# Will this change to a Trainium2 kernel pass its check?

The kernel runs 3 model parts in a row (pythia, phi, minicpm) on the 8 cores of one Trainium2 chip. It is written with Tile and Bass and kept as a source tree under src/, which a build step joins into one file. The check builds it, runs it in the instruction-level simulator with the race detector on, and compares the outputs with a reference. The source before the change passes.

## The change

~~~diff
--- a/src/common/exchange.py
+++ b/src/common/exchange.py
@@ -102,9 +102,9 @@
 def scatter_columns(exchange, name, recv, mine, arrive=True, after=None):
     exchange.broadcast(name, [(recv, mine)], after=after, rearrange="R p S n -> S p R n")
     return exchange.arrive(name, recv) if arrive else None
-def scatter_rows(exchange, name, recv, mine, each, after=None):
+def scatter_rows(exchange, name, recv, mine, each, after=None, arrive=True):
     exchange.broadcast(name, [(recv, mine)], after=after, rearrange="R (S i) f -> S (R i) f", sizes={"i": each})
-    return exchange.arrive(name, recv)
+    return exchange.arrive(name, recv) if arrive else None
 def gather_rows(exchange, name, recv, mine):
     exchange.broadcast(name, [(recv, mine)], repeat="R p f -> S (R p) f")
     return exchange.arrive(name, recv)
--- a/src/minicpm/mix.py
+++ b/src/minicpm/mix.py
@@ -52,8 +52,7 @@
     return [env.whole(name, 0)[:], env.whole(name, 1)[:, 0:P]]
 def run(env, beside, behind_mix, behind_x2):
     apply_w_uv(env)
-    send_mix(env)
-    behind_mix()
+    behind_mix(send_mix(env))
     load_tables(env, "silu")
     beside()
     clear_gate_slots(env)
--- a/src/phi/down.py
+++ b/src/phi/down.py
@@ -2,11 +2,10 @@
 from src.common.base import ALU, AX
 from src.common.evacuate import add, copy
 from src.common.partials import sum_cores
-from src.common.pipeline import copied
 from src.common.vectors import add_to_residual
 from src.common.weave import Woven
 from src.phi.attention import mix_values, transpose_p, turn_mix
-from src.phi.config import BEFORE, BEHIND, CHUNKS, CW, JT, LATE, N_CORES, NL, P, PARTS, REST, RUNS, SHARED, TOKS, TT, TW
+from src.phi.config import BEFORE, BEHIND, CHUNKS, CW, D, JT, LATE, N_CORES, NL, P, PARTS, REST, RUNS, SHARED, TOKS, TW
 from src.phi.exchanges import scatter_head, scatter_tokens, send_rows
 def part_of(c):
     return next((part, c - c0) for part, (c0, c1) in PARTS.items() if c0 <= c < c1)
@@ -34,6 +33,7 @@
     acc = [env.bank("sums0", [P, CW]) for _ in range(CHUNKS)]
     steps = [(j, c) for j in range(JT) for c in range(CHUNKS)]
     mlp = Woven([lambda j=j, c=c: hidden_products(env, acc[c][:], 0, c, j, j + 1, first=0) for j, c in steps]).run
+    prepare_residual(env, 0)
     mlp(8)
     transpose_p(env, 0)
     mlp(3)
@@ -42,23 +42,21 @@
     mix_values(env, 0)
     mlp(2)
     mix_values(env, 1)
-    prepare_residual(env)
-    env.rank(env.dve)
+    prepare_residual(env, 1)
     mlp(5)
     turn_mix(env, 0)
     mlp(4)
     turn_mix(env, 1)
     mlp()
-    partial = env.numbered("partial", 0)
     for c0, c1 in SHARED:
         rest_products(env, 0, [(acc[c][:], c) for c in range(c0, c1)], start=False)
         for c in range(c0, c1):
             mix_products(env, acc[c][:], 0, c, stop=True)
-            copy(env.dve if c % 2 else env.act, chunk(partial, c), acc[c][:])
-    add_residual(env, 0, env.dve)
-    scatter_head(env, partial)
-def chunk(tile, c):
-    return tile[:, c * CW : (c + 1) * CW]
+            take(env, 0, c, acc[c][:])
+    scatter_head(env, env.numbered("partial", 0))
+def take(env, tt, c, acc):
+    out = env.numbered("partial", tt)[:, c * CW : (c + 1) * CW]
+    return add(env.dve, out, acc, out)
 def second_tile(env, c0, c1, banks=None):
     tt, chunks, (part, _) = 1, range(c0, c1), part_of(c0)
     partial, banks = env.numbered("partial", 1), banks or [env.bank("sums1", [P, CW]) for _ in chunks]
@@ -69,13 +67,14 @@
                 rest_products(env, tt, [(bank[:], c) for bank, c in zip(banks, chunks)], start=True)
             mix_products(env, acc, tt, c)
             return hidden_products(env, acc, tt, c, 0, JT, last=JT - 1)
-        return copied(env, fill, acc, chunk(partial, c), [banks[n]])
+        return fill, lambda: [take(env, tt, c, acc)], [banks[n]]
     steps = [step(n) for n in range(len(chunks))]
     read = [env.hid, env.numbered("mixT", tt), *weights(env, part)]
-    env.pipeline.run(steps, len(steps), [env.act], [partial], name=f"phi_down_{c0}", read=read)
-def prepare_residual(env):
-    for tt in range(TT):
-        add_to_residual(env, env.total[tt][:], env.xres[:, tt, :], env.bsum[:])
+    env.pipeline.run(steps, len(steps), [env.dve], [partial], name=f"phi_down_{c0}", read=read)
+def prepare_residual(env, tt):
+    partial = env.numbered("partial", tt)
+    env.pool.memset(partial[:], 0.0)
+    add_to_residual(env, partial[:, bass.ds(env.rank(env.pool) * NL, NL)], env.xres[:, tt, :], env.bsum[:])
 def sum_head(env):
     sum_cores(env.dve, env.head[:], env.recvh[:], None, env.two[:], env.exchange.arrivals_only)
 def fold_matrices(env):
@@ -104,13 +103,11 @@
     second_tile(env, *BEFORE[1])
 def run_behind(env, bank, accs):
     second_tile(env, *BEHIND, [bank])
-    finish_tile(env, 0, accs, env.dve)
+    finish_tile(env, 0, accs, env.act)
 def run_late(env, bank):
     second_tile(env, *LATE, [bank])
-    add_residual(env, 1, env.pool)
-def add_residual(env, tt, engine):
-    own = env.numbered("partial", tt)[:, bass.ds(env.rank(engine) * NL, NL)]
-    add(engine, own, own, env.numbered("total", tt)[:])
-def send_second_tile(env):
-    scatter_tokens(env, 1)
+def send_second_tile(env, mixed):
+    scatter_tokens(env, 1, columns=slice(0, LATE[0] * CW), after=mixed, arrive=False)
+def send_last_chunk(env):
+    scatter_tokens(env, 1, columns=slice(LATE[0] * CW, D))
 
--- a/src/phi/exchanges.py
+++ b/src/phi/exchanges.py
@@ -1,6 +1,6 @@
 from src.common.exchange import scatter_columns, scatter_rows
 from src.common.handover import Rows
-from src.phi.config import FROM, N_CORES, P, RUNS, TOKS, TT
+from src.phi.config import D, FROM, N_CORES, P, RUNS, TOKS, TT
 NAMES = ("head", *(f"{what}{tt}" for what in ("sum", "out") for tt in range(TT)), "next")
 def buffers(env):
     env.rows = [Rows(env, f"rows{tt}", tt * P + first, P - first) for tt, first in enumerate(FROM)]
@@ -8,10 +8,12 @@
 def scatter_head(env, partial):
     mine = partial[0 : env.recvh.shape[0]].rearrange("p (r n) -> p r n", r=N_CORES)
     scatter_columns(env.exchange, "head", env.recvh[:], mine)
-def scatter_tokens(env, tt, after=None):
+def scatter_tokens(env, tt, columns=slice(0, D), after=None, arrive=True):
     rows = TOKS[tt] * N_CORES
     recv, partial = env.recv[0:rows], env.numbered("partial", tt)[P - rows : P]
-    scatter_rows(env.exchange, f"sum{tt}", recv, partial, TOKS[tt], after=after)
+    scatter_rows(env.exchange, f"sum{tt}", recv[:, columns], partial[:, columns], TOKS[tt], after=after, arrive=False)
+    if arrive:
+        env.exchange.arrive(f"sum{tt}", recv)
 def send_rows(env, tt):
     rows, mine = env.rows[tt], env.numbered("mine", tt)
     parts = [mine[32 * g : 32 * g + TOKS[tt], :] for g in range(RUNS)]
--- a/src/phi/plan.py
+++ b/src/phi/plan.py
@@ -63,9 +63,7 @@
     hold(DOWN, SUMMED, mixT1=[P, 3, P]),
     hold(DOWN, DOWN, F32, inverse=[P, TT, HL]),
     hold(DOWN, TRAVEL, late=True, partial0=[P, D]),
-    hold(LAST, STORED, late=True, partial1=[P, D]),
-    hold(DOWN, DOWN, F32, total0=[P, NL]),
-    hold(DOWN, SUMMED, F32, late=True, total1=[P, NL]),
+    hold(DOWN, STORED, late=True, partial1=[P, D]),
     hold(LAST, TRAVEL, late=True, head=[HEAD, NL]),
     hold(LAST, LAST, F32, two=[HEAD, 2, NL]),
     hold(TRAVEL, SCORES, late=True, mine0=[P, TW]),
--- a/src/pythia/loads.py
+++ b/src/pythia/loads.py
@@ -6,7 +6,7 @@
     tile = env.numbered("x", i)
     return Load([tile], [(tile[:, a:b], env.ins["x"][i * P : (i + 1) * P, a:b]) for a, b in zip(edges, edges[1:])])
 def first_loads(env):
-    return [x_pieces(env, 0, (0, 1024, D)), x_pieces(env, 1, (0, SPLIT, D))]
+    return [x_pieces(env, 0, (0, 1536, D)), x_pieces(env, 1, (0, SPLIT, D))]
 def angles(env):
     tokens = lambda name: env.ins[name][:, :].rearrange("(i p) e -> p i e", p=P)
     return [Load([], [(env.angles[:, j], tokens(name)) for j, name in enumerate(("cos", "sin"))])]
--- a/src/schedule.py
+++ b/src/schedule.py
@@ -122,15 +122,19 @@
     stream.run("minicpm_gate_up_load4", gate_up([4]) + minicpm_loads.first_down_loads(three))
     minicpm_attention.run_context(three)
     enter("minicpm.mix")
+    def behind_mix(mixed):
+        stream.run("minicpm_mix_down_loads", minicpm_loads.mix_down_loads(three), exchange.mark())
+        phi_down.send_second_tile(two, mixed)
     def behind_x2():
-        phi_down.send_second_tile(two)
-        stream.run("minicpm_last_down_loads", minicpm_loads.last_down_loads(three), exchange.mark())
+        gate = exchange.mark()
+        phi_down.send_last_chunk(two)
+        stream.run("minicpm_last_down_loads", minicpm_loads.last_down_loads(three), gate)
         one.rows[2].store(one, ROW)
         two.rows[0].store(two, ROW)
     minicpm_mix.run(
         three,
         lambda: phi_down.run_late(two, three.ps[phi_plan.LATE_BANK]),
-        lambda: stream.run("minicpm_mix_down_loads", minicpm_loads.mix_down_loads(three), exchange.mark()),
+        behind_mix,
         behind_x2,
     )
     enter("minicpm.ffn")
~~~

## Review

The diff adds an arrive flag to scatter_rows and splits the sum1 scatter in two sends, the first with after=mixed. This look opens src/common/exchange.py: how does broadcast count, which semaphores does it use, and what does after= gate?

~~~text
$ cat -n src/common/exchange.py | sed -n '1,80p'
1	from contextlib import ExitStack
2	from concourse import bass
3	from src.common.base import ENG, GROUPS, N_CORES
4	from src.common.order import no_wait, wait_for
5	from src.common.routes import seats
6	class Block:
7	    def __init__(self, names, buffers, sent=1, alternate=False):
8	        self.names, self.buffers, self.sent, self.alternate = list(names), list(buffers), sent, alternate
9	class Exchange:
10	    def __init__(self, tc):
11	        self.tc, self.nc, self.stack, self.cc, self.waiting = tc, tc.nc, ExitStack(), None, ()
12	    def open(self, block):
13	        self.close()
14	        names = block.names
15	        self.cc = self.stack.enter_context(self.tc.collective(
16	            replica_groups=GROUPS, shared_outs=block.buffers, sems=len(names) + block.sent,
17	            alternate_barrier_sems=block.alternate,
18	        ))
19	        sems = list(self.cc.sems)
20	        self.sents = sems[len(names) :]
21	        self.slots = dict(zip(names, sems))
22	        self.coming, self.rooted = dict.fromkeys(names, 0), dict.fromkeys(names, 0)
23	        self.triggers, self.waiting = [], set(names)
24	        self.forget_sent()
25	    def close(self):
26	        assert not self.waiting, f"nobody waits for {sorted(self.waiting)}"
27	        self.stack.close()
28	        self.cc = None
29	    def forget_sent(self):
30	        self.sources, self.broadcasts, self.pieces = [], 0, 0
31	    @property
32	    def sent(self):
33	        return self.sents[0] if self.sents else None
34	    def settle(self, seat=None, blocking=False):
35	        assert seat or not self.pieces
36	        count = self.broadcasts * self.nc.gpsimd.remote_dma_broadcast_local_sem_inc
37	        count += self.pieces * seat.engines(seat.rank, 0) if seat and seat.rank else 0
38	        self.cc.wait_inc(self.sent, count, acquire_for_writing=self.sources, block_collective=blocking)
39	    def next_sent(self):
40	        self.sents.pop(0)
41	        self.forget_sent()
42	    def broadcast(self, name, parts, sizes=None, after=None, **word):
43	        for dst, mine in parts:
44	            self.coming[name] += self.cc.remote_dma_broadcast_einops(
45	                dst, mine, remote_sem=self.slots[name], local_sem=self.sent, sizes=sizes, **word
46	            )
47	            if after is not None:
48	                wait_for(self.tc, self.cc.last_trigger.ins, after, "goes first")
49	            self.triggers.append(self.cc.last_trigger)
50	            self.sources.append(mine)
51	            self.broadcasts += 1
52	    def mark(self):
53	        return self.nc.gpsimd.nop()
54	    def send(self, name, seat, target, pairs):
55	        to, mask = seat.chip[target], seat.mask(seat.rank, target)
56	        for dst, mine in pairs:
57	            self.cc.remote_dma(
58	                dst, mine, remote_sem=self.slots[name], local_sem=self.sent, pid=to.pnc, routing_id=to.rid,
59	                dma_engine_mask=mask,
60	            )
61	    def settle_last(self):
62	        for seat in seats(self.tc, ENG.Pool):
63	            self.settle(seat, blocking=True)
64	    def to_root(self, routes):
65	        for name, pieces, _ in routes:
66	            self.rooted[name] += len(pieces(0))
67	            self.pieces += len(pieces(0))
68	            self.sources += [mine for _, mine in pieces(0)]
69	            self.waiting.remove(name)
70	        for seat in seats(self.tc, ENG.Pool):
71	            for name, pieces, buffer in routes:
72	                if seat.rank:
73	                    self.send(name, seat, 0, pieces(seat.rank))
74	                else:
75	                    engines = sum(seat.engines(r, 0) for r in range(1, N_CORES))
76	                    self.cc.wait_inc(self.slots[name], self.rooted[name] * engines, acquire=[buffer])
77	    def to_root_fused(self, name, pieces, buffer, inc):
78	        self.waiting.remove(name)
79	        for seat in seats(self.tc, ENG.Pool):
80	            if seat.rank == 0:
~~~

broadcast adds to coming[name] at each send, so two sends on sum1 add up, and after= orders the last trigger behind a given instruction. Those lines did not show arrive. This look reads the rest of the same file: what does arrive wait for?

~~~text
$ cat -n src/common/exchange.py | sed -n '80,135p'
80	            if seat.rank == 0:
81	                self.cc.wait_inc(self.slots[name], inc, acquire=[buffer])
82	                continue
83	            to = seat.chip[0]
84	            there = lambda dst: bass.Dst(dst, rid=to.rid, pnc=to.pnc, write_sem=self.slots[name].sem)
85	            self.cc.remote_dma_fused([
86	                bass.RemoteDMATransfer(dma_engine_mask=mask, srcs=[bass.Src(mine)], dsts=[there(dst)])
87	                for dst, mine, mask in pieces(seat.rank)
88	            ])
89	    def swap(self, name, pieces, buffer):
90	        self.waiting.remove(name)
91	        for seat in seats(self.tc, ENG.Pool):
92	            mate = seat.rank ^ 1
93	            self.send(name, seat, mate, pieces(seat.rank))
94	            self.cc.wait_inc(self.slots[name], seat.engines(mate, seat.rank), acquire=[buffer])
95	    def arrive(self, name, *buffers):
96	        self.waiting.remove(name)
97	        return self.cc.wait_inc(self.slots[name], self.coming.pop(name), acquire=list(buffers))
98	    def arrivals_only(self, reader):
99	        return no_wait(self.tc, reader, self.triggers, "the arrivals cover the data")
100	    def store(self, queue, rank, out, src, row=None):
101	        queue.dma_start(out=out, in_=src, cond=rank == 0, max_dma_last_dim=row)
102	def scatter_columns(exchange, name, recv, mine, arrive=True, after=None):
103	    exchange.broadcast(name, [(recv, mine)], after=after, rearrange="R p S n -> S p R n")
104	    return exchange.arrive(name, recv) if arrive else None
105	def scatter_rows(exchange, name, recv, mine, each, after=None):
106	    exchange.broadcast(name, [(recv, mine)], after=after, rearrange="R (S i) f -> S (R i) f", sizes={"i": each})
107	    return exchange.arrive(name, recv)
108	def gather_rows(exchange, name, recv, mine):
109	    exchange.broadcast(name, [(recv, mine)], repeat="R p f -> S (R p) f")
110	    return exchange.arrive(name, recv)
111	def gather_columns(exchange, name, recv, mine, runs):
112	    by_core = recv.rearrange("p (c r f) -> p c r f", c=runs, r=N_CORES)
113	    exchange.broadcast(name, [(by_core, mine)], repeat="R p c f -> S p c R f")
114	    return exchange.arrive(name, recv)
~~~

The diff passes the return value of send_mix(env) into behind_mix as mixed. This look reads the hunk's file: what is triggered and waited for after send_mix?

~~~text
$ cat -n src/minicpm/mix.py | sed -n '1,80p'
1	from src.common.base import F32, P
2	from src.common.evacuate import copy, load_tables
3	from src.common.pe import warm_bank
4	from src.minicpm.config import B, CORES, HE, HL, NL, WARM
5	from src.minicpm.exchanges import send_mix, send_x2
6	from src.minicpm.ffn import clear_gate_slots, residual
7	def apply_w_uv(env):
8	    ctx = env.ctxt[:].rearrange("p c i m -> p c (i m)")
9	    mixed = [env.whole("mixed", i) for i in range(3)]
10	    parts = [(0, range(HL)), (1, range(3)), (1, range(3, HL))]
11	    for bank, (odd, heads) in zip(mixed, parts):
12	        for c in range(2):
13	            for h in heads:
14	                for j in range(4):
15	                    r = 2 * j + odd
16	                    m, col = CORES * h + r, HE * (h - heads[0])
17	                    out = bank[32 * j : 32 * j + 25, col : col + HE]
18	                    env.mm(out, ctx[:, c, m : m + 121 : 5], env.wuv[:, c, HL * r + h, :], start=h == heads[0] and c == 0)
19	    copy(env.act, env.mixrow[:, 0:NL], mixed[0][:, 0:NL])
20	    copy(env.act, env.mixrow[:, NL + 3 * HE :], mixed[2][:, 0 : 2 * HE])
21	    copy(env.dve, env.mixrow[:, NL : NL + 3 * HE], mixed[1][:, 0 : 3 * HE])
22	def transpose_mix(env):
23	    dst = env.mixt[:].bitcast(F32).rearrange("p c j (r i) -> p c j r i", r=CORES)
24	    for c in range(5):
25	        env.tr(env.whole16("mix_turned", c)[:, 0:P], env.mrecv[:, c::5], env.ident[:])
26	        src = env.whole("mix_turned", c)[:, 0:64].rearrange("p (r j i) -> p j r i", r=CORES, j=4)
27	        copy(env.act if c % 2 == 0 else env.dve, dst[:, c], src)
28	def _halves(env):
29	    return [(env.whole("w_o", half)[:, 0 : NL // 2], slice(NL // 2 * half, NL // 2 * half + NL // 2)) for half in range(2)]
30	def open_w_o(env):
31	    for acc, columns in _halves(env):
32	        env.mm(acc[0:B], env.ident[0:B, 0:B], env.xs[:, columns], start=True)
33	def apply_w_o(env):
34	    for c in range(5):
35	        for acc, columns in _halves(env):
36	            for j in range(4):
37	                rows, w = slice(32 * j, 32 * j + 32), env.wo[j // 2][:, j % 2, c, columns]
38	                env.mm(acc[rows], env.mixt[:, c, j, :], w, start=c == 0 and j > 0)
39	    for engine, (acc, columns) in zip((env.dve, env.act), _halves(env)):
40	        copy(engine, env.part[:, columns], acc)
41	def transpose_x2(env):
42	    group = lambda h: env.whole("x2_turned", h)[64 * h : 64 * h + B, 0 : 10 * B]
43	    out = [group(h).rearrange("p (t b) -> p t b", b=B) for h in range(2)]
44	    for n in range(10):
45	        for h in range(2):
46	            t = 2 * n + h
47	            cols = env.part[:, t::10] if t < 10 else env.part[:, t : t + 10 * (B - 1) + 1 - 10 : 10]
48	            env.mm(out[h][0 : cols.shape[1], n, :], cols, env.s4[:], start=n == 0)
49	    copy(env.dve, env.x2s[0:31, 0:10], out[0][0:31])
50	    copy(env.act, env.x2s[0:31, 10:20], out[1][0:31])
51	def two_banks(env, name):
52	    return [env.whole(name, 0)[:], env.whole(name, 1)[:, 0:P]]
53	def run(env, beside, behind_mix, behind_x2):
54	    apply_w_uv(env)
55	    send_mix(env)
56	    behind_mix()
57	    load_tables(env, "silu")
58	    beside()
59	    clear_gate_slots(env)
60	    warm_bank(env, *WARM["MIX"])
61	    open_w_o(env)
62	    transpose_mix(env)
63	    apply_w_o(env)
64	    transpose_x2(env)
65	    send_x2(env)
66	    behind_x2()
67	    residual(env)
68	    warm_bank(env, *WARM["X2"])
~~~

arrive removes the name and pops coming[name] at exchange.py:95-97, so a single arrive after both sends waits for their sum. mix.py:53-68 puts beside, which is run_late, between the two sends. The value of send_mix was not shown. This grep asks who else calls the changed helpers, and who uses partial0, partial1, total and recv.

~~~text
$ grep -rnE 'def send_mix|send_mix\(|send_x2|scatter_rows|scatter_tokens|scatter_head|"partial|partial[01]|"total|total[01]|\.recv\b|recv=|add_residual|prepare_residual|phi_down\.|def add_to_residual' src
src/schedule.py:93:    phi_down.first_tile(two)
src/schedule.py:97:    phi_down.run_before(two, lambda rows: hand_to_minicpm(two, three, rows))
src/schedule.py:113:    travelling = minicpm_queries.run(three, scratch, lambda: phi_down.fold_matrices(two))
src/schedule.py:116:    phi_down.run_behind(two, three.ps[phi_plan.BEHIND_BANK], minicpm_mix.two_banks(three, "first_rows"))
src/schedule.py:126:        phi_down.send_second_tile(two)
src/schedule.py:132:        lambda: phi_down.run_late(two, three.ps[phi_plan.LATE_BANK]),
src/schedule.py:137:    last_rows = lambda: phi_down.finish_tile(two, 1, minicpm_mix.two_banks(three, "last_rows"), two.act)
src/common/vectors.py:28:def add_to_residual(env, out, x, biases):
src/common/exchange.py:105:def scatter_rows(exchange, name, recv, mine, each, after=None):
src/phi/down.py:10:from src.phi.exchanges import scatter_head, scatter_tokens, send_rows
src/phi/down.py:45:    prepare_residual(env)
src/phi/down.py:52:    partial = env.numbered("partial", 0)
src/phi/down.py:58:    add_residual(env, 0, env.dve)
src/phi/down.py:59:    scatter_head(env, partial)
src/phi/down.py:64:    partial, banks = env.numbered("partial", 1), banks or [env.bank("sums1", [P, CW]) for _ in chunks]
src/phi/down.py:76:def prepare_residual(env):
src/phi/down.py:90:    recv, select = env.recv[0:rows], env.numbered("select", tt)[0:rows]
src/phi/down.py:103:    scatter_tokens(env, 0, after=arrived)
src/phi/down.py:110:    add_residual(env, 1, env.pool)
src/phi/down.py:111:def add_residual(env, tt, engine):
src/phi/down.py:112:    own = env.numbered("partial", tt)[:, bass.ds(env.rank(engine) * NL, NL)]
src/phi/down.py:113:    add(engine, own, own, env.numbered("total", tt)[:])
src/phi/down.py:115:    scatter_tokens(env, 1)
src/phi/exchanges.py:1:from src.common.exchange import scatter_columns, scatter_rows
src/phi/exchanges.py:7:    return [env.recvh[:], env.recv[:], *(rows.dram[:, :] for rows in env.rows)]
src/phi/exchanges.py:8:def scatter_head(env, partial):
src/phi/exchanges.py:11:def scatter_tokens(env, tt, after=None):
src/phi/exchanges.py:13:    recv, partial = env.recv[0:rows], env.numbered("partial", tt)[P - rows : P]
src/phi/exchanges.py:14:    scatter_rows(env.exchange, f"sum{tt}", recv, partial, TOKS[tt], after=after)
src/phi/plan.py:60:    hold(QK, STORED, recv=[P, D]),
src/phi/plan.py:65:    hold(DOWN, TRAVEL, late=True, partial0=[P, D]),
src/phi/plan.py:66:    hold(LAST, STORED, late=True, partial1=[P, D]),
src/phi/plan.py:67:    hold(DOWN, DOWN, F32, total0=[P, NL]),
src/phi/plan.py:68:    hold(DOWN, SUMMED, F32, late=True, total1=[P, NL]),
src/minicpm/mix.py:5:from src.minicpm.exchanges import send_mix, send_x2
src/minicpm/mix.py:55:    send_mix(env)
src/minicpm/mix.py:65:    send_x2(env)
src/minicpm/exchanges.py:2:from src.common.exchange import gather_rows, scatter_columns, scatter_rows
src/minicpm/exchanges.py:8:    scatter_rows(env.exchange, "latent", env.kvrecv[:], env.kvsend[:], BL)
src/minicpm/exchanges.py:10:    return scatter_rows(env.exchange, "query", env.qrecv[:], env.qsend[:], BL)
(45 lines in all)
~~~

The grep did not show the value that send_mix returns. It did show one tile recv for both sum0 and sum1 (src/phi/exchanges.py:13, plan.py:60), so a sum1 send issued sooner may land on sum0 bytes still being read. This look reads down.py: who reads recv and the partials, and on which engine?

~~~text
$ cat -n src/phi/down.py | sed -n '30,109p'
30	    for n, (acc, c) in enumerate(accs):
31	        rows = slice(n * REST, (n + 1) * REST)
32	        env.pe.matmul(acc, env.numbered("mixT", tt)[rows, 2, :], weight(env, "wo", 2, c)[rows], start=start, stop=False)
33	def first_tile(env):
34	    acc = [env.bank("sums0", [P, CW]) for _ in range(CHUNKS)]
35	    steps = [(j, c) for j in range(JT) for c in range(CHUNKS)]
36	    mlp = Woven([lambda j=j, c=c: hidden_products(env, acc[c][:], 0, c, j, j + 1, first=0) for j, c in steps]).run
37	    mlp(8)
38	    transpose_p(env, 0)
39	    mlp(3)
40	    transpose_p(env, 1)
41	    mlp(4)
42	    mix_values(env, 0)
43	    mlp(2)
44	    mix_values(env, 1)
45	    prepare_residual(env)
46	    env.rank(env.dve)
47	    mlp(5)
48	    turn_mix(env, 0)
49	    mlp(4)
50	    turn_mix(env, 1)
51	    mlp()
52	    partial = env.numbered("partial", 0)
53	    for c0, c1 in SHARED:
54	        rest_products(env, 0, [(acc[c][:], c) for c in range(c0, c1)], start=False)
55	        for c in range(c0, c1):
56	            mix_products(env, acc[c][:], 0, c, stop=True)
57	            copy(env.dve if c % 2 else env.act, chunk(partial, c), acc[c][:])
58	    add_residual(env, 0, env.dve)
59	    scatter_head(env, partial)
60	def chunk(tile, c):
61	    return tile[:, c * CW : (c + 1) * CW]
62	def second_tile(env, c0, c1, banks=None):
63	    tt, chunks, (part, _) = 1, range(c0, c1), part_of(c0)
64	    partial, banks = env.numbered("partial", 1), banks or [env.bank("sums1", [P, CW]) for _ in chunks]
65	    def step(n):
66	        c, acc = chunks[n], banks[n][:]
67	        def fill():
68	            if n == 0:
69	                rest_products(env, tt, [(bank[:], c) for bank, c in zip(banks, chunks)], start=True)
70	            mix_products(env, acc, tt, c)
71	            return hidden_products(env, acc, tt, c, 0, JT, last=JT - 1)
72	        return copied(env, fill, acc, chunk(partial, c), [banks[n]])
73	    steps = [step(n) for n in range(len(chunks))]
74	    read = [env.hid, env.numbered("mixT", tt), *weights(env, part)]
75	    env.pipeline.run(steps, len(steps), [env.act], [partial], name=f"phi_down_{c0}", read=read)
76	def prepare_residual(env):
77	    for tt in range(TT):
78	        add_to_residual(env, env.total[tt][:], env.xres[:, tt, :], env.bsum[:])
79	def sum_head(env):
80	    sum_cores(env.dve, env.head[:], env.recvh[:], None, env.two[:], env.exchange.arrivals_only)
81	def fold_matrices(env):
82	    for tt, tok in enumerate(TOKS):
83	        select, rows = env.numbered("select", tt), tok * N_CORES
84	        env.dve.memset(select[:], 0.0)
85	        with env.nc.allow_low_precision("sums of one-hot rows are exact"):
86	            same = env.ident[0:rows, 0:rows].rearrange("p (r t) -> p t r", t=tok)
87	            env.dve.tensor_reduce(out=select[0:rows, 0:tok], in_=same, axis=AX.X, op=ALU.add)
88	def finish_tile(env, tt, accs, engine):
89	    rows, mine, at = TOKS[tt] * N_CORES, env.numbered("mine", tt), 0
90	    recv, select = env.recv[0:rows], env.numbered("select", tt)[0:rows]
91	    for acc in accs:
92	        end = at + acc.shape[1]
93	        for g in range(RUNS):
94	            part = recv[:, g * TW + at : g * TW + end]
95	            env.exchange.arrivals_only(env.mm(acc[32 * g : 32 * g + 32, :], select, part, start=True))
96	        copy(engine, mine[:, at:end], acc)
97	        at = end
98	    send_rows(env, tt)
99	def run_before(env, hand_over):
100	    second_tile(env, *BEFORE[0])
101	    sum_head(env)
102	    arrived = hand_over(env.head[:])
103	    scatter_tokens(env, 0, after=arrived)
104	    second_tile(env, *BEFORE[1])
105	def run_behind(env, bank, accs):
106	    second_tile(env, *BEHIND, [bank])
107	    finish_tile(env, 0, accs, env.dve)
108	def run_late(env, bank):
109	    second_tile(env, *LATE, [bank])
~~~

down.py:88-98 makes PE read recv in finish_tile with arrivals_only, which drops the wait for triggers; run_behind reads it before the sends of the mix block. add_to_residual's engine and the value of send_mix stay unshown. This grep asks for both, and for wait_for, no_wait, add, rank and the phi column constants that split sum1.

~~~text
$ grep -rnE '^def (wait_for|no_wait|add|copy|send_mix|send_x2|add_to_residual|copied)\b|def rank|return gather_rows|gather_rows\(|scatter_columns\(|^ +(tc\.|return|env\.(dve|pool|act)|engine\.|nc\.|bass\.|add_|seen|ranks?|self\.ranks?).*(dep|order|residual|tensor_tensor|rank|wait|biases)|^(BEFORE|BEHIND|LATE|PARTS|TOKS|CHUNKS|CW|NL|FROM|RUNS|TW|SHARED)\b.*=|biases' src
grep: Unmatched ( or \(
~~~

The pattern was malformed, so no answer came on the engine of add_to_residual or the value of send_mix. This grep asks for the definition of some helpers that the diff calls, the send_mix body's calls, env.rank, and the phi constants that place columns LATE[0]*CW.

~~~text
$ grep -rnE 'def (wait_for|no_wait|add|add_to_residual|copied|rank|send_mix|send_x2|take)[(]|gather_rows[(]|scatter_columns[(]|^(BEFORE|BEHIND|LATE|PARTS|CHUNKS|CW|FROM|TOKS|SHARED|REST|LAST|STORED|SUMMED|DOWN|TRAVEL)\b|add_to_residual[(]|BEFORE.*BEHIND|CHUNKS.*=|, CW|"mixed?"|"x2"|"sum[01]"|add_dependency|add_dep' src
src/pythia/sums.py:22:        add_to_residual(env, env.xres[:, i], env.x16[:, i], env.bsum[:])
src/pythia/sums.py:26:    scatter_columns(env.exchange, f"sum{i}", here, mine, arrive=False, after=env.handed.get(i - RECEIVERS))
src/pythia/config.py:18:REST = FQ - 2 * P
src/pythia/config.py:27:PARTS = 2
src/pythia/plan.py:9:STORED = "phi.qk"
src/common/evacuate.py:19:def add(engine, out, a, b):
src/common/order.py:2:def wait_for(tc, inst, after, reason):
src/common/order.py:5:def no_wait(tc, inst, others, reason):
src/common/weave.py:4:    def add(self, steps):
src/common/vectors.py:28:def add_to_residual(env, out, x, biases):
src/common/exchange.py:102:def scatter_columns(exchange, name, recv, mine, arrive=True, after=None):
src/common/exchange.py:108:def gather_rows(exchange, name, recv, mine):
src/common/program.py:51:    def rank(self, engine):
src/common/pipeline.py:2:def copied(env, fill, acc, out, tiles):
src/phi/down.py:9:from src.phi.config import BEFORE, BEHIND, CHUNKS, CW, JT, LATE, N_CORES, NL, P, PARTS, REST, RUNS, SHARED, TOKS, TT, TW
src/phi/down.py:34:    acc = [env.bank("sums0", [P, CW]) for _ in range(CHUNKS)]
src/phi/down.py:64:    partial, banks = env.numbered("partial", 1), banks or [env.bank("sums1", [P, CW]) for _ in chunks]
src/phi/down.py:78:        add_to_residual(env, env.total[tt][:], env.xres[:, tt, :], env.bsum[:])
src/phi/config.py:20:CHUNKS = 5
src/phi/config.py:21:CW = D // CHUNKS
src/phi/config.py:22:PARTS = {"a": (0, 3), "b": (3, 4), "c": (4, 5)}
src/phi/config.py:23:REST = NL - 2 * P
src/phi/config.py:28:SHARED = ((0, 2), (2, 4), (4, 5))
src/phi/config.py:29:BEFORE = (0, 2), (2, 3)
src/phi/config.py:30:BEHIND, LATE = (3, 4), (4, 5)
src/phi/config.py:32:FROM = (HEAD, 0)
src/phi/config.py:33:TOKS = tuple((P - first) // N_CORES for first in FROM)
src/phi/exchanges.py:10:    scatter_columns(env.exchange, "head", env.recvh[:], mine)
src/minicpm/mix.py:9:    mixed = [env.whole("mixed", i) for i in range(3)]
src/minicpm/config.py:26:WQ_CHUNKS = ((0, 7), (7, 14), (14, 20))
src/minicpm/config.py:27:WG_CHUNKS = ((0, 5), (5, 10), (10, 15), (15, 18), (18, 20))
src/minicpm/config.py:29:WD_CHUNKS = ((0, 1), (1, 2), (2, 5))
src/minicpm/exchanges.py:4:NAMES = ("query", "mix", "x2", "shares", "out", "latent")
src/minicpm/exchanges.py:11:def send_mix(env):
src/minicpm/exchanges.py:12:    return gather_rows(env.exchange, "mix", env.mrecv[:], env.mixrow[0::8, :])
src/minicpm/exchanges.py:13:def send_x2(env):
src/minicpm/exchanges.py:15:    return gather_rows(env.exchange, "x2", env.x2t[:].rearrange("p t b -> p (t b)"), rows)
src/minicpm/exchanges.py:17:    scatter_columns(env.exchange, "shares", env.precv[:], env.psend[:])
src/minicpm/plan.py:21:    stream(GIVEN, FRONT, **by_cut("wq", WQ_CHUNKS, lambda n: [P, n, QW]), wuk=[P, 2, HL * HE]),
src/minicpm/plan.py:62:    stream(MIX, FFN, **w_down(1, len(WD_CHUNKS)), wdr=[REM, D], wdl0=[P, D // 2], wdl1=[P, D // 2]),
~~~

send_mix returns the arrival wait of mix (minicpm/exchanges.py:12 with exchange.py:97), so mixed is an instruction; CHUNKS = 5 and LATE = (4, 5) split sum1 after column 4*CW. Add_to_residual's engine is still unshown. The diff lengthens partial1 and drops both total tiles; this look asks what the phase constants are.

~~~text
$ cat -n src/phi/plan.py | sed -n '1,80p'
1	from src.common.arena import banks, by_cut, each, hold, stream
2	from src.common.base import F32, N_CORES, P
3	from src.phi.config import (
4	    CW, D, DC, DOWNS, E, FIRST_CUTS, FL, HEAD, HL, JT, KC, KD, KS, MID_CUT, NL, NORM_CUT, PARTS, ROT, ROWS, T, TT,
5	    TW, UP_CUTS,
6	)
7	FIRST, EARLY, LATE, TURN, BEFORE, UP, MID, NORM, QK, V, DOWN, LAST = (
8	    "pythia.up", "pythia.down", "pythia.late", "pythia.turn", "pythia.last",
9	    "phi.up", "phi.mid", "phi.norm", "phi.qk", "phi.v", "phi.down", "phi.last",
10	)
11	TAIL, TRAVEL, SCORES, SUMMED, STORED = (
12	    "minicpm.queries", "minicpm.travel", "minicpm.scores", "minicpm.mix", "minicpm.ffn",
13	)
14	def w_up(n0, n1):
15	    return dict(list(by_cut("wup", UP_CUTS, lambda n: [P, n, FL]).items())[n0:n1])
16	def some(name, first, end, shape):
17	    return {f"{name}{i}": shape for i in range(first, end)}
18	def all_parts(stage, name, first, end):
19	    ends = {"a": LAST, "b": TRAVEL, "c": SUMMED}
20	    shape = lambda part: [P, (PARTS[part][1] - PARTS[part][0]) * CW]
21	    return [stream(stage, ends[part], **some(f"{name}_{part}", first, end, shape(part))) for part in PARTS]
22	BEHIND_BANK, LATE_BANK = 3, 5
23	PLAN = [
24	    stream(FIRST, UP, **w_up(0, FIRST_CUTS)),
25	    hold(EARLY, BEFORE, gain_bias=[P, 2, KS, KC]),
26	    hold(EARLY, MID, late=True, x=[P, TT, D]),
27	    stream(EARLY, UP, **w_up(FIRST_CUTS, MID_CUT)),
28	    stream(EARLY, MID, **w_up(MID_CUT, NORM_CUT)),
29	    stream(EARLY, NORM, **w_up(NORM_CUT, len(UP_CUTS))),
30	    stream(EARLY, QK, **each("wqk", [[P, 2, KC, NL]] * KS)),
31	    hold(EARLY, NORM, late=True, cos=[P, TT, ROT], sin=[P, TT, ROT], bup=[P, JT]),
32	    hold(EARLY, UP, F32, stats=[P, TT, KS * 6], eps=[P, 1]),
33	    hold(LATE, NORM, xg0=[P, KC, TT, P + 2]),
34	    hold(LATE, NORM, F32, gbf=[P, KD, 2]),
35	    hold(EARLY, V, F32, mask=[P, P]),
36	    hold(LATE, UP, F32, mv=[P, TT, 2], s32=[P, 2, TT]),
37	    hold(LATE, UP, parts0=[P, 2, TT], parts1=[P, 2, TT]),
38	    hold(TURN, NORM, late=True, biases=[1, len(ROWS), NL]),
39	    hold(UP, NORM, late=True, bout=[P, 2, NL]),
40	    hold(UP, NORM, xg1=[P, KD - KC, TT, P + 2]),
41	    hold(UP, NORM, F32, scaled=[P, KC, T]),
42	    hold(UP, NORM, F32, 2, shifts=[P, KC, T]),
43	    hold(UP, V, F32, cos2=[P, TT, 2, ROT], sin2=[P, TT, 2, ROT], spread=[P, 2, T], bupf=[P, JT]),
44	    hold(UP, V, bqkv=[P, 3, NL]),
45	    hold(UP, DOWN, xres=[P, TT, NL]),
46	    hold(UP, DOWN, F32, bsum=[P, NL]),
47	    stream(TURN, V, **some("wv", 0, KS - 1, [P, KC, NL])),
48	    stream(BEFORE, V, **some("wv", KS - 1, KS, [P, KC, NL])),
49	    hold(NORM, V, F32, saved=[P, JT, TT, P + 2]),
50	    hold(UP, V, hT=[P, KD, T]),
51	    *(part for j0, j1, stage in zip((0, *DOWNS), DOWNS, (BEFORE, UP, MID)) for part in all_parts(stage, "wdown", j0, j1)),
52	    *all_parts(NORM, "wo", 0, 3),
53	    hold(QK, V, qk=[P, TT, 2 * HL, E], qkT=[E, 2 * HL, T]),
54	    hold(QK, V, F32, qk_full=[P, 2, NL], rot_a=[P, 2 * HL, 2 * ROT], rot_b=[P, 2 * HL, 2 * ROT]),
55	    hold(QK, V, F32, neg=[P, TT, HL], up_bias=[P, JT]),
56	    hold(QK, DOWN, F32, sums=[P, TT, HL]),
57	    hold(QK, DOWN, p0=[P, HL, P], p1=[P, HL, T], v=[P, TT, NL]),
58	    hold(QK, SUMMED, hid=[P, JT, T]),
59	    hold(QK, TAIL, recvh=[HEAD, N_CORES, NL]),
60	    hold(QK, STORED, recv=[P, D]),
61	    hold(LAST, STORED, select0=[P, 32], select1=[P, 32]),
62	    hold(DOWN, DOWN, pT=[P, HL, 3 * P], mix=[P, TT, 3 * P], mixT0=[P, 3, P]),
63	    hold(DOWN, SUMMED, mixT1=[P, 3, P]),
64	    hold(DOWN, DOWN, F32, inverse=[P, TT, HL]),
65	    hold(DOWN, TRAVEL, late=True, partial0=[P, D]),
66	    hold(LAST, STORED, late=True, partial1=[P, D]),
67	    hold(DOWN, DOWN, F32, total0=[P, NL]),
68	    hold(DOWN, SUMMED, F32, late=True, total1=[P, NL]),
69	    hold(LAST, TRAVEL, late=True, head=[HEAD, NL]),
70	    hold(LAST, LAST, F32, two=[HEAD, 2, NL]),
71	    hold(TRAVEL, SCORES, late=True, mine0=[P, TW]),
72	    hold(SUMMED, STORED, late=True, mine1=[P, TW]),
73	    banks(BEFORE, UP, turned=(6, 7)),
74	    banks(UP, UP, up=(0, 1, 2, 3, 4, 5), spread=7),
75	    banks(QK, QK, qk=(6, 0)),
76	    banks(QK, V, qk_turned=(2, 7), scores=(6, 5, 0, 1)),
77	    banks(V, V, v=(3, 4)),
78	    banks(DOWN, DOWN, p_turned=(6, 0), mix=(1, 6), mix_turned=(0, 1)),
79	    banks(DOWN, DOWN, sums0=(7, 2, 5, 3, 4)),
80	    banks(LAST, LAST, sums1=(0, 6, 1)),
~~~

The plan keeps recv and partial1 to minicpm.ffn, so both sum1 sends fall inside their holds; how holds are placed was not shown there. Hazards named: (1) sum1 part one overwriting recv read for sum0, (2) run_late writing partial1 while part one is unsettled, (3) a sent or sum1 count, (4) Pool order, (5) engine of the residual, (6) SBUF size. This look asks where settle, arrivals and waits fall in schedule.py.

~~~text
$ cat -n src/schedule.py | sed -n '84,160p'
84	    phi_qkv.run_qk(two)
85	    enter("phi.v")
86	    stream.run("minicpm_early_loads", minicpm_loads.early_loads(three))
87	    phi_qkv.run_v(two)
88	    enter("phi.down")
89	    stream.run("minicpm_cache_loads", minicpm_loads.cache_loads(three))
90	    one.rows[3].store(one, ROW)
91	    stream.run("minicpm_w_uv", minicpm_loads.w_uv(three))
92	    minicpm_queries.first_constants(three)
93	    phi_down.first_tile(two)
94	    enter("phi.last")
95	    stream.run("minicpm_w_o0", minicpm_loads.w_o(three, 0), exchange.mark())
96	    minicpm_queries.ahead(three)
97	    phi_down.run_before(two, lambda rows: hand_to_minicpm(two, three, rows))
98	def hand_to_minicpm(two, three, rows):
99	    arrived = hand_over(two, "next", three.x[:], rows.unsqueeze(1), own=(two.pool, three.xs[:].unsqueeze(1)))
100	    three.stream.run("minicpm_w_o1", minicpm_loads.w_o(three, 1), two.exchange.mark())
101	    two.exchange.store(two.sp, two.rank(two.sp), two.out[0 : three.x.shape[0], :], three.x[:], row=ROW)
102	    return arrived
103	def store_last(two, after):
104	    two.stream.wait(after)
105	    two.rows[1].store(two)
106	def run_minicpm(program, one, two, three):
107	    enter, exchange, stream = program.arena.enter, program.exchange, program.stream
108	    enter("minicpm.queries")
109	    three.by_hand()
110	    gate_up = minicpm_loads.gate_up(three)
111	    stream.run("minicpm_gate_up_load0", gate_up([0]))
112	    scratch = two.recvh[:].rearrange("p r n -> p (r n)")
113	    travelling = minicpm_queries.run(three, scratch, lambda: phi_down.fold_matrices(two))
114	    enter("minicpm.travel")
115	    stream.run("minicpm_gate_up_load1", gate_up([1, 2]), travelling)
116	    phi_down.run_behind(two, three.ps[phi_plan.BEHIND_BANK], minicpm_mix.two_banks(three, "first_rows"))
117	    minicpm_keys.early_latents(three, 0)
118	    enter("minicpm.scores")
119	    stream.run("minicpm_gate_up_load3", gate_up([3]))
120	    minicpm_attention.run_scores(three)
121	    enter("minicpm.context")
122	    stream.run("minicpm_gate_up_load4", gate_up([4]) + minicpm_loads.first_down_loads(three))
123	    minicpm_attention.run_context(three)
124	    enter("minicpm.mix")
125	    def behind_x2():
126	        phi_down.send_second_tile(two)
127	        stream.run("minicpm_last_down_loads", minicpm_loads.last_down_loads(three), exchange.mark())
128	        one.rows[2].store(one, ROW)
129	        two.rows[0].store(two, ROW)
130	    minicpm_mix.run(
131	        three,
132	        lambda: phi_down.run_late(two, three.ps[phi_plan.LATE_BANK]),
133	        lambda: stream.run("minicpm_mix_down_loads", minicpm_loads.mix_down_loads(three), exchange.mark()),
134	        behind_x2,
135	    )
136	    enter("minicpm.ffn")
137	    last_rows = lambda: phi_down.finish_tile(two, 1, minicpm_mix.two_banks(three, "last_rows"), two.act)
138	    minicpm_ffn.run(three, last_rows, lambda left: store_last(two, left))
~~~

schedule.py:84-138 shows no settle or local-completion wait; both sum1 sends and run_late lie in minicpm.mix. Still undecided are the residual engine and how run_late may write partial1 while part one is unsettled. This grep over src/common/pipeline.py asks for its functions and critical sections.

~~~text
$ grep -rnE '(vectors|pipeline|order|evacuate)\.py|tensor_tensor|def |critical|writ|add_dep|depend|return.*(acc|fill|priority)|pool\.|dve\.' src/common/pipeline.py
2:def copied(env, fill, acc, out, tiles):
3:    return fill, lambda: [copy(env.act, out, acc)], tiles
5:    def __init__(self, tc):
8:    def alone(self, fill, finished, name):
10:        with self.tc.tile_critical(name=name, done=done):
13:    def run(self, steps, banks, engines, finished, name, read=()):
16:        with self.tc.tile_critical(name=name, done=done):
~~~

The grep showed that pipeline.run opens a tile_critical, and copied is defined beside it, with a drain that copies on act; the residual engine stays open. The diff moves the drain to DVE with an in-place add on partial. This look asks how run orders the drain's read of partial, the engine count and the finished tiles.

~~~text
$ cat -n src/common/pipeline.py | sed -n '1,60p'
1	from src.common.evacuate import copy
2	def copied(env, fill, acc, out, tiles):
3	    return fill, lambda: [copy(env.act, out, acc)], tiles
4	class Pipeline:
5	    def __init__(self, tc):
6	        self.tc = tc
7	        self.full, self.free = tc.alloc_semaphore("pipeline_full"), tc.alloc_semaphore("pipeline_free")
8	    def alone(self, fill, finished, name):
9	        done = {}
10	        with self.tc.tile_critical(name=name, done=done):
11	            fill().then_inc(self.full, 1)
12	            done[(self.full, 1)] = finished
13	    def run(self, steps, banks, engines, finished, name, read=()):
14	        pe, counts, done = self.tc.nc.tensor, [], {}
15	        assert len(engines) == 1 or banks >= len(steps) and not any(tiles for _, _, tiles in steps), name
16	        with self.tc.tile_critical(name=name, done=done):
17	            for n, (fill, drain, tiles) in enumerate(steps):
18	                if n >= banks:
19	                    pe.wait_ge(self.free, counts[n - banks])
20	                fill().then_inc(self.full, 1)
21	                for engine in engines:
22	                    engine.wait_ge(self.full, n + 1)
23	                drained = drain()
24	                for inst in drained:
25	                    inst.then_inc(self.free, 1)
26	                counts.append((counts[-1] if counts else 0) + len(drained))
27	                done[(self.free, counts[-1])] = list(tiles)
28	            done[(self.free, counts[-1])] += finished
29	            done[(self.full, len(steps))] = list(read)
~~~

pipeline.py:16-29 waits full before each drain, counts free, and marks whole partial finished at the end; the entry wait for its earlier writer was not shown. The diff has add_to_residual write a slice of partial that env.rank(env.pool) places. This grep over src/common asks which engine runs add_to_residual and what add does.

~~~text
$ grep -rnE 'def (add|rank|wait_for|no_wait|add_to_residual)[(]|^    (return )?(engine|env\.(pool|dve|act)|tc|nc)\.|^    (return )?add[(]|tensor_tensor|^    (add|for|out|return|inst) |biases|ranks?\[|value_load|rank_of|depend' src/common
src/common/evacuate.py:3:    return (engine.tensor_copy if hasattr(engine, "tensor_copy") else engine.copy)(out=out, in_=src)
src/common/evacuate.py:7:    return engine.mul(out, src, gain)
src/common/evacuate.py:11:    return engine.activation(out=out, in_=src, func=ACT.Identity, scale=gain, bias=bias)
src/common/evacuate.py:12:def scale_slices(engines, outs, srcs, gains, biases=None):
src/common/evacuate.py:13:    for i, (out, src, gain) in enumerate(zip(outs, srcs, gains)):
src/common/evacuate.py:15:        if biases is None:
src/common/evacuate.py:18:            scale_add(engine, out, src, gain, biases[i])
src/common/evacuate.py:19:def add(engine, out, a, b):
src/common/evacuate.py:20:    return engine.tensor_tensor(out=out, in0=a, in1=b, op=ALU.add)
src/common/evacuate.py:22:    return engine.tensor_tensor(out=out, in0=a, in1=b, op=ALU.mult)
src/common/evacuate.py:24:    return env.act.activation(out=out, in_=src, func=ACT.Gelu_apprx_tanh, bias=bias, scale=1.0)
src/common/evacuate.py:27:    env.act.preload_act_table_set(TABLES[name])
src/common/evacuate.py:30:    env.dve.tensor_tensor(out=low, in0=src, in1=high, op=ALU.subtract)
src/common/partials.py:4:    return w.rearrange("p (s c n) -> p c s n", s=N_CORES, c=chunks)[:, c]
src/common/partials.py:15:    for i, part in enumerate(parts):
src/common/handover.py:7:    return gather_columns(env.exchange, name, x, mine, 1)
src/common/norm.py:3:    for i, chunk in enumerate(chunks):
src/common/norm.py:7:    env.act.activation(out=junk, in_=part, func=ACT.Identity, accum_out=acc[:, 0:1])
src/common/norm.py:8:    env.act.mul(acc[:, 1:2], acc[:, 0:1], -1.0 / n)
src/common/norm.py:9:    env.act.mul(triple[:, 1:2], acc[:, 0:1], 1.0 / n)
src/common/norm.py:11:    env.act.activation(out=junk, in_=part, func=ACT.Square, bias=acc[:, 1:2], accum_out=triple[:, 2:3])
src/common/norm.py:13:    env.dve.bn_aggr(out=out, in_=triples)
src/common/norm.py:15:    env.act.activation(out=out, in_=variance, func=ACT.Ln, bias=eps)
src/common/norm.py:16:    env.act.activation(out=out, in_=out, func=ACT.Exp, scale=-0.5)
src/common/norm.py:18:    env.act.activation(junk, row, ACT.Square, accum_out=total)
src/common/norm.py:20:    env.dve.tensor_scalar(out, squares, 1.0 / count, eps, ALU.mult, ALU.add)
src/common/norm.py:21:    env.pool.tensor_tensor(out, out, minus_half[0 : out.shape[0], 0 : out.shape[1]], ALU.pow)
src/common/packer.py:14:    for s in sorted(slots, key=lambda s: s.name):
src/common/packer.py:16:    for group in groups.values():
src/common/packer.py:29:    return (0, 8, 4)[gap] if first.late else (0, 3, 1)[gap] if second.loaded else int(gap == 1)
src/common/packer.py:99:    return score, at
src/common/packer.py:104:    for seed in range(SEED, SEED + ROUNDS):
src/common/packer.py:108:    for bundle, offset in zip(parts, at):
src/common/packer.py:110:    return score
src/common/arena.py:43:    return [Slot(name, shape, dtype, first, last, bufs, late, loaded) for name, shape in shapes.items()]
src/common/arena.py:45:    return hold(first, last, loaded=True, **shapes)
src/common/arena.py:47:    return [Banks(name, first, last, n) for name, n in numbers.items()]
src/common/arena.py:49:    return {f"{name}{i}": shape for i, shape in enumerate(shapes)}
src/common/arena.py:51:    return each(name, (shape(k1 - k0) for k0, k1 in cuts))
src/common/arena.py:53:    return next((i, k - k0) for i, (k0, k1) in enumerate(cuts) if k0 <= k < k1)
(83 lines in all)
~~~

The last grep showed add as engine.tensor_tensor (evacuate.py:19-20), but was cut at 40 lines before vectors.py, so the engine of add_to_residual stays open. The size of the packed SBUF and the way Tile tracks column regions also stay open. Does the changed kernel pass?

## Verdict

1. The change sends sum1 in two parts: columns below 4*CW behind mix, the last chunk behind x2. It also puts the residual into partial beforehand and adds on DVE.
2. Overwrite of recv, the weightiest risk: both sums use one recv (exchanges.py:13, plan.py:60), and PE reads it for sum0 at down.py:95, called from run_behind (schedule.py:116). Before, the send came after x2. Now after=mixed holds the trigger (exchange.py:47-48) behind the arrival of mix (minicpm/exchanges.py:12, exchange.py:97). Mix rows of a core follow its apply_w_uv products (mix.py:18-21), issued on PE after those reads, so likely safe on every core.
3. Counts: broadcast adds to coming (exchange.py:44), and the one arrive comes after both sends and pops the sum (95-97). schedule.py:84-138 calls no settle. Closed for sum1.
4. Late write: run_late writes columns from 4*CW, the first part reads those below. pipeline.py:28 finishes whole partial1; that Tile separates the columns is likely, not read: open.
5. Residual: the memset precedes the residual, and each chunk adds in place, replacing copy then add. The engine inside add_to_residual, likely Pool, was not read: open.
6. SBUF: partial1 lives from phi.down, total0 and total1 go. The packing was not read: open, likely fits.
7. Open points weigh less than the closed order; the kernel likely passes.

Forecast: passes.

## The check

~~~text
tile_stack_pythia_phi_minicpm.py: 50 modules, 2894 lines
Relative error of output 0 in the simulator: 4.098e-03
Relative error of output 1 in the simulator: 6.195e-03
Relative error of output 2 in the simulator: 7.914e-03
1 passed
~~~

## What the pass rests on

The run answered the question: the changed kernel passes, with relative errors of 4.098e-03, 6.195e-03 and 7.914e-03. The order after=mixed is the likely main guard of recv. This grep asks where the latent and query exchanges are sent and used, since either could order the cores in the same way between run_behind and mix.

~~~text
$ grep -rnE '"latent"|"query"|send_latent|send_quer|kvrecv|qrecv|kvsend|send_rows|wait_inc|\.settle|next_sent|early_latents|arrive[(]|def run_scores|def run_context' src
src/pythia/sums.py:28:        env.exchange.arrive(f"sum{i}", env.groups[i][:])
src/pythia/sums.py:34:    env.exchange.settle()
src/pythia/sums.py:35:    env.exchange.next_sent()
src/pythia/down.py:61:            sums.settle(env)
src/schedule.py:80:    exchange.settle_last()
src/schedule.py:117:    minicpm_keys.early_latents(three, 0)
src/common/packer.py:109:        bundle.settle(offset)
src/common/exchange.py:38:        self.cc.wait_inc(self.sent, count, acquire_for_writing=self.sources, block_collective=blocking)
src/common/exchange.py:39:    def next_sent(self):
src/common/exchange.py:63:            self.settle(seat, blocking=True)
src/common/exchange.py:76:                    self.cc.wait_inc(self.slots[name], self.rooted[name] * engines, acquire=[buffer])
src/common/exchange.py:81:                self.cc.wait_inc(self.slots[name], inc, acquire=[buffer])
src/common/exchange.py:94:            self.cc.wait_inc(self.slots[name], seat.engines(mate, seat.rank), acquire=[buffer])
src/common/exchange.py:95:    def arrive(self, name, *buffers):
src/common/exchange.py:97:        return self.cc.wait_inc(self.slots[name], self.coming.pop(name), acquire=list(buffers))
src/common/exchange.py:104:    return exchange.arrive(name, recv) if arrive else None
src/common/exchange.py:107:    return exchange.arrive(name, recv) if arrive else None
src/common/exchange.py:110:    return exchange.arrive(name, recv)
src/common/exchange.py:114:    return exchange.arrive(name, recv)
src/phi/down.py:9:from src.phi.exchanges import scatter_head, scatter_tokens, send_rows
src/phi/down.py:97:    send_rows(env, tt)
src/phi/exchanges.py:16:        env.exchange.arrive(f"sum{tt}", recv)
src/phi/exchanges.py:17:def send_rows(env, tt):
src/minicpm/queries.py:8:from src.minicpm.exchanges import send_new_latent, send_queries
src/minicpm/queries.py:82:    q, down = env.whole("q_sum")[0:HQ, 0 : HL * B], env.whole("latent")[0:B, 0:KV]
src/minicpm/queries.py:87:    env.act.activation(env.kvsend[:], down, ACT.Copy, scale=env.ra[0:B])
src/minicpm/queries.py:117:    send_queries(env)
src/minicpm/exchanges.py:4:NAMES = ("query", "mix", "x2", "shares", "out", "latent")
src/minicpm/exchanges.py:6:    return [t[:] for t in (env.x, env.qrecv, env.kvrecv, env.mrecv, env.x2t, env.precv)]
src/minicpm/exchanges.py:8:    scatter_rows(env.exchange, "latent", env.kvrecv[:], env.kvsend[:], BL)
src/minicpm/exchanges.py:9:def send_queries(env):
src/minicpm/exchanges.py:10:    return scatter_rows(env.exchange, "query", env.qrecv[:], env.qsend[:], BL)
src/minicpm/plan.py:39:    hold(FRONT, SCORES, late=True, qsend=[B, HL * ROW], kvsend=[B, KV]),
src/minicpm/plan.py:41:    hold(GIVEN, SCORES, qrecv=[B, HL * ROW], kvrecv=[B, KV]),
src/minicpm/attention.py:8:    early_latents, k_turned, latents, new_latent, new_latent_columns, new_latent_values, new_scores,
src/minicpm/attention.py:17:            env.tr(out, env.qrecv[:, ROW * h + C : ROW * h + ROW], ident)
src/minicpm/attention.py:20:            env.tr(lat[n][:, h].rearrange("p r i -> p (r i)"), env.qrecv[:, ROW * h + P * n : ROW * h + P * n + P], ident)
src/minicpm/attention.py:86:def run_scores(env):
src/minicpm/attention.py:87:    early_latents(env, 1)
src/minicpm/attention.py:109:def run_context(env):
(43 lines in all)
~~~

The passing run leaves open which engine runs add_to_residual. A second candidate guard is the memset of partial in prepare_residual. This look asks what add_to_residual writes and on which engine.

~~~text
$ cat -n src/common/vectors.py | sed -n '20,40p'
20	    env.mm(acc, ones[0:1, :], row, start=True)
21	def bias_columns(env, name, out, rows):
22	    ps = env.bank(name, [rows.shape[1], rows.shape[0]], rows.dtype)
23	    transpose(env, [(ps[:], rows)])
24	    copy(env.dve, out, ps[:])
25	def sum_of_biases(env, out, a, b):
26	    assert out.dtype == F32
27	    add(env.pool, out, a, b)
28	def add_to_residual(env, out, x, biases):
29	    add(env.pool, out, x, biases)
~~~

add_to_residual runs on Pool (vectors.py:28-29), which matches env.rank(env.pool). send_queries is called at minicpm/queries.py:117, before run_behind; the place of send_new_latent's call was not shown. This grep over lib/concourse/tile.py asks where wait_inc is defined.

~~~text
$ grep -rnE 'def wait_inc|block_collective|acquire_for_writing|def remote_dma_broadcast' lib/concourse/tile.py
(library or docs, not printed)
~~~

The grep pointed to wait_inc at lib/concourse/tile.py line 727. This look asks whether a later trigger, issued without after=mixed, would wait for the mix arrival anyway.

~~~text
$ cat -n lib/concourse/tile.py | sed -n '727,806p'
(library or docs, not printed)
~~~

By the docstring of wait_inc in lib/concourse/tile.py, the marker on one of the block's own semaphores, without block_collective, executes nothing itself; on this core, later accesses of the acquired buffers are held until the arrivals, as are some further instructions that it lists. Whether the first sum1 send would wait without after=mixed is left to a run. Query sends precede run_behind. What happens to the first sum1 part once that edge is gone?

The edge after=mixed in send_second_tile holds the first part of sum1 until the mix rows of all cores have arrived. A core sends its mix row only after its PE has finished the products of finish_tile for tile 0, which read recv. Without the edge, a core that has issued its own mix send may trigger sum1 at once and overwrite recv on a peer whose PE still reads the sum0 rows. The race detector should report a remote write of recv that nothing orders with those matmul reads.

~~~diff
--- a/src/phi/down.py
+++ b/src/phi/down.py
@@ -107,7 +107,7 @@
 def run_late(env, bank):
     second_tile(env, *LATE, [bank])
 def send_second_tile(env, mixed):
-    scatter_tokens(env, 1, columns=slice(0, LATE[0] * CW), after=mixed, arrive=False)
+    scatter_tokens(env, 1, columns=slice(0, LATE[0] * CW), arrive=False)
 def send_last_chunk(env):
     scatter_tokens(env, 1, columns=slice(LATE[0] * CW, D))
 
~~~

Data race: the race detector should stop the run with a RaceCondition on recv, between a remote write of the first sum1 part and a PE read of the sum0 rows in finish_tile at down.py:94 on another core.

~~~text
tile_stack_pythia_phi_minicpm.py: 50 modules, 2894 lines
E   concourse.bass_interp.WorkerRaceCondition: Worker process crashed during simulation: 1 (exit code 1), 2 (exit code 1), 3 (exit code 1), 4 (exit code 1), 5 (exit code 1), 6 (exit code 1), 7 (exit code 1)
E   Worker 1 raised bass_rust.RaceCondition: Multi-core race on phi_recv_6648: prior op issued by core 0, current op issued by core 4 (detected on core 0)
E   WRITE(phi_recv_6648) without proper synchronization with prior op READ(phi_recv_6648) which is core 0 PE instruction #3066, but this WRITE is only synchronized with core 0 PE instructions through #3019.
E   Prior Instruction I-7398 :  PE Matmult wait:S[Activation_88]>=186 out=[dt.float32@minicpm_bank7_7209_set:[[512, 32], [1, 512]]] in=[dt.bfloat16@phi_recv_6648_set:[[2560, 96], [1, 512]], dt.bfloat16@phi_select0_7349_set:[[32, 96], [1, 32]]] start_tensor_calc=True stop_tensor_calc=True tile_size=(128, 32) tile_position=(0, 0) ldweights=False  layer=timed_kernel
E   Current Instruction I-8503 :  PL RemoteDMABroadcastHostgenTriggerAnt wait:S[collective_2_88]>=32 out=[dt.bfloat16@phi_recv_6648_set:[[2560, 128], [1, 2048]]] in=[dt.bfloat16@phi_partial1_7008_set:[[2560, 128], [1, 2048]]] contiguous_bytes=4096 remote_sem=116 remote_sem_name=collective_3_88 local_sem_update=SyncUpdate(sync_type='semaphore', id=147, ant_name='DMAHOSTGEN2_88', update_mode='sem-add-imm', update_value=16, update_reg=None) src_stride_d=4194304 src_stride_i=262144 src_stride_j=0 dst_stride_s=4194304 dst_stride_i=262144 dst_stride_j=0 dim_i=16 dim_j=1 dst_shared=False cce=0 cce_dtype=0 replica_group_size=8 port_peer_only=False  layer=timed_kernel
E   Prior READ AP: PhysicalAccessPattern(ap=[[2560, 96], [1, 512]], offset=0, dtype=dt.bfloat16, dynamic_ap_info=None, memref='phi_recv_6648', memsetref='phi_recv_6648_set', shape_register=None, bass_ap=None)
E   Current WRITE AP: PhysicalAccessPattern(ap=[[2560, 16], [1, 2048]], offset=163840, dtype=dt.bfloat16, dynamic_ap_info=None, memref='phi_recv_6648', memsetref='phi_recv_6648_set', shape_register=None, bass_ap=None)
E   Shadow view of prior READ:2682
E   Shadow view of current WRITE:3643
E   Prior Instruction Traceback:
E     File "test_sim_stack_pythia_phi_minicpm.py", line 1161, in test_tile_stack_pythia_phi_minicpm
E       _rtest()
E     File "test_sim_stack_pythia_phi_minicpm.py", line 867, in test_tile_stack_pythia_phi_minicpm
E       _ret = tile_stack_pythia_phi_minicpm_kernel(tc, ins, outs)
E     File "src/main.py:9, in tile_stack_pythia_phi_minicpm_kernel
E       schedule__run(tc, ins, outs)
E     File "src/schedule.py:38, in schedule__run
E       schedule__run_minicpm(program, one, two, three)
E     File "src/schedule.py:116, in schedule__run_minicpm
E       phi_down__run_behind(two, three.ps[phi_plan__BEHIND_BANK], minicpm_mix__two_banks(three, "first_rows"))
E     File "src/phi/down.py:106, in phi_down__run_behind
E       phi_down__finish_tile(env, 0, accs, env.act)
E     File "src/phi/down.py:94, in phi_down__finish_tile
E       env.exchange.arrivals_only(env.mm(acc[32 * g : 32 * g + 32, :], select, part, start=True))
E     File "src/common/program.py:54, in mm
E       return self.pe.matmul(out, lhsT=lhsT, rhs=rhs, start=start, stop=True, skip_group_check=True)
E   Current Instruction Traceback:
E     File "test_sim_stack_pythia_phi_minicpm.py", line 1161, in test_tile_stack_pythia_phi_minicpm
E       _rtest()
E     File "test_sim_stack_pythia_phi_minicpm.py", line 867, in test_tile_stack_pythia_phi_minicpm
E       _ret = tile_stack_pythia_phi_minicpm_kernel(tc, ins, outs)
E     File "src/main.py:9, in tile_stack_pythia_phi_minicpm_kernel
E       schedule__run(tc, ins, outs)
E     File "src/schedule.py:38, in schedule__run
E       schedule__run_minicpm(program, one, two, three)
E     File "src/schedule.py:134, in schedule__run_minicpm
E       minicpm_mix__run(
E     File "src/minicpm/mix.py:55, in minicpm_mix__run
E       behind_mix(minicpm_exchanges__send_mix(env))
E     File "src/schedule.py:127, in behind_mix
...
E       trigger = self.tc.nc.gpsimd.remote_dma_broadcast_einops(
E     File "concourse/bass.py", line 830, in remote_dma_broadcast_einops
E   (The other workers' errors are in this exception's `raised`, and on stderr.)
1 failed
~~~

## Why

In src/phi/down.py, send_second_tile passes after=mixed, which ties the trigger of the first sum1 part to the mix arrival that send_mix returns. That part writes recv, which PE reads for sum0 in finish_tile; the mix row is filled from products traced after those reads. With the edge the kernel passed. With only the edge removed, the race detector reported a RaceCondition on phi_recv: a broadcast write issued by core 4 was not synchronized with a PE Matmult read on core 0. The runs do not isolate the memset, the in-place adds on DVE or the single arrive.

In these versions, sum1 sends into the reused recv held when issued behind x2, or behind mix with the trigger tied to the mix arrival; the send behind mix without that tie raced with the sum0 reads.

Read before the verdict: src/common/exchange.py:1-80, src/common/exchange.py:80-135, src/minicpm/mix.py:1-80, src/phi/down.py:30-109, src/phi/plan.py:1-80, src/schedule.py:84-160, src/common/pipeline.py:1-60.
